# Will this change to a Trainium2 kernel pass its check?

The kernel runs 3 model parts in a row (pythia, gemma, granited) on the 8 cores of one Trainium2 chip. It is written with Tile and Bass and kept as a source tree under src/, which a build step joins into one file. The check builds it, runs it in the instruction-level simulator with the race detector on, and compares the outputs with a reference. The source before the change passes.

## The change

~~~diff
--- a/src/common/rows.py
+++ b/src/common/rows.py
@@ -24,11 +24,6 @@
             nc.gpsimd.tensor_copy(self.select[:, b, ROWS * b : ROWS * (b + 1)], first[:])
     def scatter(self, window, out, parts, key=None):
         window.scatter(out, parts, "R (S i) b f -> S (R i) b f", key)
-    def send_first(self, window, out, parts, key):
-        window.send(lambda rank: [
-            (owner, out[ROWS * rank : ROWS * (rank + 1), 2 * j : 2 * j + 2, :], parts[32 * j + ROWS * owner : 32 * j + ROWS * (owner + 1)])
-            for owner in range(2) for j in range(4)
-        ], 1, out, parts, lambda rank: 0 if rank > 1 else 4 * CORES, key)
     def add_parts(self, ps, received):
         for _ in grouped(self.nc, ps[:], 2, lambda b, j: (self.select[:, b, :], received[:, 2 * j + b, :])):
             pass
--- a/src/gemma/plan.py
+++ b/src/gemma/plan.py
@@ -13,7 +13,7 @@
     "kv_all": area(161.5, 4, "p_out", "g_mid"),
     "x_rows": area(165.5, 2.25, "p_out", "g_mid"),
     "tables": area(167.75, 4, "p_out", "g_mid"),
-    "sums": area(171.75, 2.75, "p_out", "r2e"),
+    "sums": area(171.75, 2.75, "p_out", "r1e"),
     "w_gu0": area(0, 27, "g_attn", "g_mid"),
     "recv_o": area(27, 18, "g_attn", "g_mid"),
     "part_o": area(45, 9, "g_attn", "g_mid"),
@@ -28,32 +28,31 @@
     "q_work": area(193, 4, "g_attn", "g_mid"),
     "junk": area(147.5, 5, "g_attn"),
     "xT_first": area(188.5, 4.5, "p_out", "g_attn"),
-    "small": area(198.5, 8.25, "g_attn", "r2e"),
-    "hid0": area(152.5, 4.5, "g_mid", "r1e"),
-    "hid1": area(157, 4.5, "g_mid", "r1e"),
+    "small": area(198.5, 8.25, "g_attn", "r1e"),
+    "hid0": area(152.5, 4.5, "g_mid", "r0e"),
+    "hid1": area(157, 4.5, "g_mid", "r1d"),
     "w_gu1": area(77.5, 27, "g_up"),
     "w_gu2": area(27, 27, "g_up", "g_rows"),
-    "w_down0": area(0, 10.25, "g_up", "r0d"),
-    "w_down1": area(10.25, 10.25, "g_up", "r1b"),
-    "w_down2": area(104.75, 10.25, "g_up", "r1e"),
-    "w_down3": area(115, 10.25, "g_up", "r1e"),
+    "w_down0": area(0, 10.25, "g_up", "r0c"),
+    "w_down1": area(10.25, 10.25, "g_up", "r0e"),
+    "w_down2": area(104.5, 10.25, "g_up", "r1d"),
+    "w_down3": area(114.75, 10.25, "g_up", "r1d"),
     "recv0": area(82.5, 4.5, "g_down", "r2e"),
     "recv1": area(58.5, 4.5, "g_rows", "r2e"),
-    "recv2": area(63, 4.5, "r0b", "r2e"),
-    "recv3": area(67.5, 4.5, "r0b", "r2e"),
-    "part": area(87, 5.75, "g_down", "r1e"),
+    "recv2": area(63, 4.5, "r0b", "r1e"),
+    "recv3": area(67.5, 4.5, "r0b", "r1e"),
+    "part": area(87, 7, "g_down", "r1e"),
     "o_mine": area(169.5, 2.25, "g_down", "r2e"),
-    "work": area(92.75, 3.5, "g_down", "r2e"),
-    "first": area(100.25, 4.5, "g_down", "r2e"),
-    "y1_3": area(13, 4.5, "r2a", "r2e"),
+    "work": area(94, 3.75, "g_down", "r1e"),
+    "y1_3": area(13, 4.5, "r1a", "r2e"),
     "acc": banks(0, 4, "p_out", "g_up"),
     "turned": banks(4, 2, "p_out", "g_up"),
     "short": banks(6, 2, "p_out", "g_up"),
     "gate": banks(6, 2, "g_up", "g_rows"),
     "up": banks(4, 2, "g_up", "g_rows"),
     "acc_beside": banks(0, 2, "g_down", "r2b"),
-    "turned_beside": banks(2, 1, "g_down", "r2e"),
-    "short_beside": banks(3, 1, "g_down", "r2e"),
+    "turned_beside": banks(2, 1, "g_down", "r2b"),
+    "short_beside": banks(3, 1, "g_down", "r2b"),
 }
 SCRATCH = {
     "junk": {"junk": 1}, "q_work": {"by_cos": 1, "by_sin": 1, "rotated": 4},
@@ -72,7 +71,7 @@
         "h2T0": ("h2T0", [P, NCH // 2, CORES, DS]),
         "h2T1": ("h2T1", [P, NCH // 2, CORES, DS]),
     }, arrivals=3 * NCH, counted=True),
-    "end0": Spec({"recv0": ("recv0", [P, CORES, DS])}, 7, counted=True, wait=True),
+    "end0": Spec({"recv0": ("recv0", [P, CORES, DS])}, 5, counted=True),
     "end1": Spec({"recv1": ("recv1", [P, CORES, DS])}, 6, counted=True),
 }
 
--- a/src/gemma/stage_attention.py
+++ b/src/gemma/stage_attention.py
@@ -16,7 +16,8 @@
     "rd": oproj.step_rd, "h": oproj.step_h, "th2": oproj.step_th2, "he": oproj.step_he, "hx": oproj.step_hx,
     "w": up.step_w, "u": up.step_u, "g": up.step_g, "gm": up.step_gm,
     "add_one_to_gains": add_one_to_gains, "take_x_rows": take_x_rows, "mid": up.enter_mid,
-    "rows": lambda L: L.open_window("rows"), "settle": lambda L: L.exchange.settle(1),
+    "rows": lambda L: L.open_window("rows"),
+    "warm": lambda L, n: L.consts.warm_up(L.acc([P, 512]), n), "settle": lambda L: L.exchange.settle(1),
 }
 STEPS = """
 sq0 rs0 rp0 kve0 kvx0 settle tx10 sq1 tx11 xe10 xe11 tx12 rs1
@@ -26,8 +27,8 @@
 od06 o07 th1 od04 k3 oc07 mm1 px01 ex1 v3 pn1 rq2 qa3 kve3 kvx3 add_one_to_gains rk2 tq2 tp1 q3 pe1 qe2 tk2 a1
 ke2 rq3 me1 s2 o10 th2 o11 ap0 oc11 mm2 od10 ex2 tq3 o12 o13 ya0 od12 qe3 pn2 ts0 oc13 yg0 o14
 o15 ra0 tp2 rk3 rb0 oc15 o16 o17 px10 oc17 x10 pe2 tk3 od14 yc0 a2 od16 me2 tz0 ke3 px11 o20 rc0
-s3 rd0 od20 o21 o22 h0 oc21 o23 th3 o24 th20 mm3 o25 he0 od24 ex3 hx0 pn3 tp3 o26 pe3 od26 oc23
-o27 oc25 a3 oc27 ap1 me3 px21 o30 ya1 o31 oc31 ts1 o32 ra1 yg1 o33 rb1 od22 oc33 x11 px20 o34
+s3 rd0 od20 o21 o22 h0 oc21 o23 th3 o24 th20 mm3 o25 warm4 he0 od24 ex3 hx0 pn3 tp3 o26 pe3 warm2 od26 oc23
+o27 oc25 a3 oc27 ap1 me3 px21 o30 ya1 o31 oc31 ts1 o32 warm3 ra1 yg1 o33 rb1 od22 oc33 x11 px20 o34
 o35 od30 yc1 od32 tz1 px30 mid w00 rc1 rd1 h1 g00 oc35 th21 u00 he1 hx1 o36 od36 ap2 ya2 ts2 o37 ra2
 gm00 w01 rb2 oc37 od34 yg2 px31 x12 yc2 tz2 u01 rc2 rd2 h2 w02 th22 g02 w10 he2 hx2 ap3 g10 g01
 gm01 u10 ya3 ts3 w11 ra3 yg3 rb3 x13 u11 yc3 g11 tz3 u02 rc3 rd3 h3 w12 gm02 gm10 th23 w20 he3
--- a/src/gemma/stage_down.py
+++ b/src/gemma/stage_down.py
@@ -1,30 +1,16 @@
 from src.common.handover import Output
 from src.common.names import ALU, BF16, CORES, F32, P
 from src.common.norms import square_sum
-from src.common.pe import accumulate, copy_in_turn, grouped
+from src.common.pe import accumulate, copy_in_turn
 from src.gemma.config import DS, MJ, NCH, TC
 from src.gemma.oproj import power, row_mean, row_sum
 from src.gemma.stage_up import run_later
-PARTS = 5
-FIRST = 32
-def place_part(L):
-    L.pieces += 1
-    L.exchange.settle_key(("part", L.pieces - PARTS))
-    return L.pieces, L.place("part", [P, 2, DS], BF16, bufs=PARTS)
-def project_first(L, h):
-    if h == 0:
-        L.part["first"] = place_part(L)
-    ps, columns = L.acc([P, DS]), slice(h * DS, (h + 1) * DS)
-    for _ in grouped(L.nc, ps[:], MJ, lambda k, j: (L.hid[0][:, k, 0, 0:FIRST], L.w_down[j][:, k, columns])):
-        pass
-    copy_in_turn(L.nc, h)(L.part["first"][1][:, h, :], ps[:])
-def exchange_first(L):
-    number, part = L.part["first"]
-    L.layout.send_first(L.end0, L.first, part, ("part", number))
 def project_down(L, c, b):
     nc = L.nc
     if b % 2 == 0:
-        L.part[c, b // 2] = place_part(L)
+        L.pieces += 1
+        L.exchange.settle_key(("part", L.pieces - 6))
+        L.part[c, b // 2] = L.pieces, L.place("part", [P, 2, DS], BF16, bufs=6)
     ps = L.acc([P, DS])
     columns = slice(b % 2 * DS, (b % 2 + 1) * DS)
     accumulate(nc, ps[:], [(L.hid[c // 2][:, k, c % 2, :], L.w_down[b // 2][:, k, columns]) for k in range(MJ)])
@@ -32,34 +18,30 @@
 def exchange_piece(L, c, n):
     number, part = L.part[c, n]
     L.layout.scatter(L.end[c], L.t[f"recv{c}"][:, 2 * n : 2 * n + 2, :], part[:], ("part", number))
-def sum_rows(L, c, received=None):
+def sum_rows(L, c):
     nc = L.nc
     L.ps_y2[c] = L.short([P, DS])
-    L.layout.add_parts(L.ps_y2[c], received or L.t[f"recv{c}"])
+    L.layout.add_parts(L.ps_y2[c], L.t[f"recv{c}"])
     L.st_mine[2, c] = L.shelf("work").tile("ss2", [P, 1], F32, bufs=2)
     squares = L.shelf("work").tile("squares", [P, DS], BF16, bufs=2)
     square_sum(nc, squares[:], L.ps_y2[c][:], L.st_mine[2, c][:])
-    L.y2[c] = L.shelf("work").tile("y2", [P, DS], F32, bufs=2)
-    nc.vector.tensor_tensor(L.y2[c][:], L.ps_y2[c][:], L.gains[:, 2, :], ALU.mult)
-def row_norm(L, c, out=None):
+def row_norm(L, c):
     total = row_sum(L, L.st_mine[2, c])
     r3 = L.shelf("work").tile("r3", [P, 1], F32, bufs=2)
     row_mean(L, r3, total)
+    y2 = L.shelf("work").tile("y2", [P, DS], F32, bufs=2)
+    L.nc.vector.tensor_tensor(y2[:], L.ps_y2[c][:], L.gains[:, 2, :], ALU.mult)
     power(L, r3)
-    out = out or L.o_mine[:, c, :]
-    L.nc.vector.scalar_tensor_tensor(out, L.y2[c][:], r3[:], L.x1[:, c, :], ALU.mult, ALU.add)
-def sum_first(L):
-    sum_rows(L, 0, L.first)
-def norm_first(L):
-    L.o_first = L.shelf("sums").tile("o_first", [P, DS], BF16)
-    row_norm(L, 0, L.o_first[:])
-def finish_first(L):
-    L.layout.gather(L.end[1], L.y.tile, L.o_first[:])
+    L.nc.vector.scalar_tensor_tensor(
+        L.o_mine[:, c, :], y2[:], r3[:], L.x1[:, c, :], ALU.mult, ALU.add
+    )
 def rows_at(L, c):
-    return (L.first, L.t["recv0"], L.t["recv1"], L.t.get("y1_3"))[c]
+    return (L.y.tile, L.t["recv0"], L.t["recv1"], L.t.get("y1_3"))[c]
 def finish(L, c):
-    window = (L.end0, L.end0, L.end1, L.end.get(NCH))[c]
-    L.layout.send_to_root(window, rows_at(L, c)[:], L.o_mine[:, c, :])
+    if c:
+        L.layout.send_to_root(L.end[c - 1 if c < NCH - 1 else NCH], rows_at(L, c)[:], L.o_mine[:, c, :])
+    else:
+        L.layout.gather(L.end[1], rows_at(L, c), L.o_mine[:, c, :])
 def store(L, c):
     tile = rows_at(L, c)
     Output(L, tile).store(slice(c * TC, (c + 1) * TC), tile[:].rearrange("t b f -> t (b f)"))
@@ -67,9 +49,7 @@
     L.beside, L.pieces, L.end = "_beside", 0, {}
     L.o_mine = L.place("o_mine", [P, NCH, DS], BF16)
     L.exchange.settle()
-    L.tile("first", [P, CORES, DS], BF16, "first")
-    L.nc.gpsimd.memset(L.first[:], 0.0)
-    L.open_window("end0", L.first)
+    L.open_window("end0")
     L.end[0] = L.end0
 def open_second(L):
     L.arena.enter("g_rows")
@@ -86,8 +66,7 @@
         step = lambda do: lambda *numbers: do(self.L, *numbers)
         return {
             "D": step(project_down), "X": step(exchange_piece), "S": step(sum_rows), "N": step(row_norm),
-            "F": step(finish), "Y": step(store), "O": step(open_second), "U": step(run_later), "E": step(project_first),
-            "T": step(exchange_first), "A": step(sum_first), "B": step(norm_first), "C": step(finish_first),
+            "F": step(finish), "Y": step(store), "O": step(open_second), "U": step(run_later),
         }
     def place(self, n):
         names = ("y1_3",) if n else ("recv2", "recv3")
--- a/src/granited/attend.py
+++ b/src/granited/attend.py
@@ -69,5 +69,5 @@
             mt[64 * d : 64 * d + 64].rearrange("p t (h n) -> p t h n", h=2),
             a[:, d], b[:, d], op=ALU.add,
         )
-    L.mix = L.gather("mix", mt[:].rearrange("p t b -> p (t b)"), "mt")
+    L.mix = L.gather(f"mix{l}", mt[:].rearrange("p t b -> p (t b)"), "mt")
 
--- a/src/granited/layer.py
+++ b/src/granited/layer.py
@@ -25,10 +25,10 @@
     def load_early(self):
         self.program.rank_on("gpsimd")
         self.w = self.stream.follow("granited", all_loads(self))
-        self.w.until((0, "q0"))
+        self.w.until((0, "gu2"))
         self.tables = Tables(self)
     def build_early(self):
-        self.w.until((0, "q1"))
+        self.w.until((0, "d0"))
 def pick_rows(L, by_column, scale, out):
     junk = L.small("junk", [128, 32], F32)
     L.nc.vector.scalar_tensor_tensor(
--- a/src/granited/mlp.py
+++ b/src/granited/mlp.py
@@ -34,7 +34,7 @@
     nc.vector.scalar_tensor_tensor(hid[:], ga[:], L.rr, gu[:, 128:256], op0=ALU.mult, op1=ALU.mult)
     ht = L.source("ht", [128, 128], BF16, DMA_ALIGN)
     nc.vector.transpose(ht[:], hid[:].rearrange("p (f t) -> p t f", t=4))
-    L.hid = L.gather_rows("hid", ht[:], "ht")
+    L.hid = L.gather_rows(f"hid{l}", ht[:], "ht")
 def down_proj(L, l):
     hid, y = L.hid, L.psum()
     for t in range(2):
--- a/src/granited/plan.py
+++ b/src/granited/plan.py
@@ -3,8 +3,11 @@
 from src.common.names import CORES, P
 from src.granited.config import B
 AREAS = {
-    "gathered0": area(77.5, 5, "r0b", "r2e"),
-    "gathered1": area(152.5, 4, "r2a", "r2e"),
+    "gathered0": area(77.5, 5, "r0b", "r1a"),
+    "gathered1": area(8, 5, "r1a", "r2a"),
+    "gathered2": area(28.5, 3, "r1a", "r2e"),
+    "gathered3": area(144.5, 1, "r1a", "r2e"),
+    "gathered4": area(152.5, 4, "r1a", "r2e"),
     "table32": area(151.5, 0.75, "g_up", "r2e"),
     "consts": area(72, 5, "g_up", "r2e"),
     "kt": area(127.5, 8.25, "g_down", "r2a"),
@@ -14,19 +17,18 @@
     "warming": banks(0, 1, "r1a", "r2e"),
 }
 PAGES = {
-    "g_up": {0: "k0 58.5 k1 54 kv 63 q0 67.5"},
-    "g_down": {0: "q1 77.5 v0 147.5 v1 20.5 o0 161.5 o1 165.5 gu0 174.5 gu1 182.5 gu2 190.5 d0 96.25"},
+    "g_up": {0: "k0 58.5 k1 54 kv 63 q0 67.5 v0 147.5 v1 20.5 o0 161.5 o1 165.5 gu0 174.5 gu1 182.5 gu2 190.5"},
+    "g_down": {0: "q1 77.5 d0 98"},
     "r0a": {0: "gu3 40.5 d1 24.5 d2 136.5 d3 140.5", 1: "k0 48.5"},
     "r0b": {1: "k1 54"},
     "r0c": {1: "kv 147.5 q0 20.5"},
-    "r0d": {1: "q1 161.5 v0 165.5"},
-    "r0e": {1: "v1 0 o0 4 o1 174.5 gu0 182.5 gu1 190.5 gu2 40.5"},
-    "r1a": {1: "gu3 136.5 d0 96.25 d1 24.5 d2 48.5 d3 54", 2: "k0 178.5"},
-    "r1b": {2: "k1 147.5 kv 20.5 q0 161.5"},
-    "r1c": {2: "q1 8 v0 165.5 v1 0"},
+    "r0d": {1: "q1 161.5 v0 165.5 v1 0 o0 4"},
+    "r0e": {1: "o1 174.5 gu0 182.5 gu1 190.5 gu2 40.5"},
+    "r1a": {1: "gu3 136.5 d0 98 d1 24.5 d2 48.5 d3 54", 2: "k0 178.5"},
+    "r1b": {2: "k1 147.5 kv 20.5 q0 161.5 q1 77.5"},
+    "r1c": {2: "v0 165.5 v1 0"},
     "r1d": {2: "o0 4 o1 174.5"},
-    "r1e": {2: "gu0 182.5 gu1 190.5 gu2 40.5 d0 136.5 d1 140.5"},
-    "r2a": {2: "gu3 115 d2 107 d3 156.5"},
+    "r1e": {2: "gu0 114.75 gu1 182.5 gu2 190.5 gu3 40.5 d0 136.5 d1 140.5 d2 104.5 d3 156.5"},
 }
 LAST_USE = {"kv": "a", "q": "a", "v": "b", "o": "c", "gu": "d", "d": "e"}
 def pages(stage):
@@ -38,12 +40,14 @@
         tag = key.rstrip("0123456789")
         last = (f"r{l - 1}e" if l else "g_down") if tag == "k" else f"r{l}{LAST_USE[tag]}"
         AREAS[f"{key}_{l}"] = area(at, 8 if tag == "gu" else 4, stage, last)
-def gathered(n, names):
-    for name in names.split():
-        shape = [B, CORES, 256] if name == "last" else [P, CORES, 4 * B if name == "hid" else 2 * B]
-        yield name, (f"gathered{n}", shape)
+def gathered(*names_of):
+    for n, names in names_of:
+        for name in names.split():
+            shape = [B, CORES, 256] if name == "last" else [P, CORES, 4 * B if name.startswith("hid") else 2 * B]
+            yield name, (f"gathered{n}", shape)
+FIRST = dict(gathered((0, "mix0 xm0 hid0 xa1")))
+REST = dict(gathered((1, "mix1 xm1 hid1 xa2"), (2, "mix2 hid2"), (3, "xm2"), (4, "last")))
 WINDOWS = {
-    "gathers0": Spec(dict(gathered(0, "mix xm hid xa")), 11 + 8, counted=True),
-    "gathers1": Spec(dict(gathered(1, "last")), 2, counted=True, wait=True),
+    "gathers0": Spec(FIRST, len(FIRST) + 8, counted=True), "gathers1": Spec(REST, len(REST) + 1, counted=True)
 }
 
--- a/src/granited/stage_decoder.py
+++ b/src/granited/stage_decoder.py
@@ -8,16 +8,18 @@
 from src.granited.project import alloc_keys, prep_keys, project_kv, project_q
 from src.granited.residual import Residual, first_x
 LN_EXP, TANH = "natural_log_exp_and_others", "exp_and_others"
-INPUT = "E0 E1 T rope keys0 keys1 keys2 keys3 O U1 A mark loads_behind L8 B C U2 r0a begin first L5"
+INPUT = (
+    "D00 D01 X00 rope D02 D03 X01 D04 D05 X02 D06 D07 X03 keys0 keys1 keys2 keys3 O U1 S0 N0 F0 U2 "
+    "r0a begin first Y0 L5"
+)
 ORDERS = (
-    "kv q score r0b open0 L1 soft D00 turn mix r0c L2 tanh D01 X00 D10 D11 X10 D20 D21 X20 input out "
-    "r0d L2 D30 D31 X30 D02 D03 X01 D12 gate_up silu r0e L3 D13 X11 D04 D05 X02 D22 D23 down loads_behind L3 "
-    "exchange_behind X21 ahead send next0 next1 D06 D07 X03 next2 next3",
-    "r1a L6 kv q score r1b L3 soft D32 turn mix r1c L3 tanh D33 X31 D14 D15 X12 S0 D24 N0 out r1d L2 D25 X22 D34 D35 X32 "
-    "D16 gate_up exchange_behind F0 silu r1e L5 D17 X13 D26 D27 X23 D36 S1 D37 X33 N1 down ahead send "
-    "next0 next1 next2 next3 S2 w2 N2",
-    "r2a open1 L3 kv exchange_behind F1 F2 q score r2b soft S3 turn mix tanh N3 w18 r2c out F3 w12 r2d gate_up silu "
-    "stores_behind Y0 Y1 Y2 Y3 w10 r2e down",
+    "kv q score r0b open0 L1 soft D10 turn mix r0c L2 tanh D11 X10 D20 D21 X20 D30 D31 X30 input out "
+    "r0d L4 D12 D13 X11 D14 D15 X12 gate_up silu r0e L1 D22 D23 D32 D33 D16 down loads_behind L3 exchange_behind "
+    "X21 X31 ahead send D17 X13 next0 next1 next2 next3",
+    "r1a open1 L6 kv q score r1b L4 soft D24 turn mix r1c L2 tanh S1 D25 X22 N1 D34 D35 X32 out r1d L2 D26 D27 X23 "
+    "D36 D37 X33 gate_up exchange_behind F1 silu r1e L8 S2 w2 N2 w12 down ahead send next0 next1 next2 next3 S3 w2 N3",
+    "r2a kv exchange_behind F2 F3 q score r2b soft w4 turn mix tanh w18 r2c out w12 r2d gate_up silu stores_behind "
+    "Y1 Y2 Y3 w10 r2e down",
 )
 def begin(L, y):
     L.nc.scalar.preload_act_table_set(LN_EXP)
@@ -29,9 +31,9 @@
     L.open_window(f"gathers{n}", *before.place(n))
     before.use(n, getattr(L, f"gathers{n}"))
 def out(L, l):
-    L.x = L.residual.send("xm", out_proj(L, l))[:]
+    L.x = L.residual.send(f"xm{l}", out_proj(L, l))[:]
 def send(L, l):
-    L.x = L.residual.send("xa", L.y)[:]
+    L.x = L.residual.send(f"xa{l + 1}", L.y)[:]
 def ahead(L):
     alloc_keys(L)
     L.nc.scalar.preload_act_table_set(LN_EXP)
@@ -41,7 +43,6 @@
         stages = {f"r{l}{part}": (lambda stage: lambda: L.arena.enter(stage))(f"r{l}{part}") for part in "abcde"}
         run_script(order, {
             **stages, **before.words(), "L": lambda n: L.w.some(n),
-            "mark": lambda: setattr(L, "arrived", L.nc.tensor.nop()),
             "loads_behind": lambda: wait_behind(L, L.nc.sync, L.arrived),
             "exchange_behind": lambda: wait_behind(L, L.nc.gpsimd, L.arrived),
             "stores_behind": lambda: wait_behind(L, L.nc.sync, L.nc.gpsimd.nop()),
~~~

## Review

The first question is how the areas of src/gemma/plan.py are laid out before the change, with their offsets, sizes and lifetimes.

~~~text
$ cat -n src/gemma/plan.py | sed -n '1,80p'
1	from src.common.arena import area, banks
2	from src.common.exchange import Spec
3	from src.common.names import CORES, P
4	from src.gemma.config import DS, NCH, TC
5	AREAS = {
6	    "w_k": area(97.5, 4.5, "p_out", "g_attn"),
7	    "w_v": area(102, 4.5, "p_out", "g_attn"),
8	    "w_q": area(106.5, 9, "p_out", "g_attn"),
9	    "w_o": area(115.5, 9, "p_out", "g_mid"),
10	    "rotary": area(124.5, 2, "p_out", "g_mid"),
11	    "gain_row": area(152.5, 4.5, "p_out", "g_attn"),
12	    "gain_a": area(157, 4.5, "p_out", "g_attn"),
13	    "kv_all": area(161.5, 4, "p_out", "g_mid"),
14	    "x_rows": area(165.5, 2.25, "p_out", "g_mid"),
15	    "tables": area(167.75, 4, "p_out", "g_mid"),
16	    "sums": area(171.75, 2.75, "p_out", "r2e"),
17	    "w_gu0": area(0, 27, "g_attn", "g_mid"),
18	    "recv_o": area(27, 18, "g_attn", "g_mid"),
19	    "part_o": area(45, 9, "g_attn", "g_mid"),
20	    "xT": area(57.5, 13.5, "g_attn"),
21	    "qT": area(71, 2, "g_attn", "g_mid"),
22	    "kT": area(73, 2, "g_attn", "g_mid"),
23	    "kv_mine": area(75, 2, "g_attn", "g_mid"),
24	    "h2T0": area(127.5, 9, "g_attn", "g_up"),
25	    "h2T1": area(136.5, 9, "g_attn", "g_rows"),
26	    "act": area(145.5, 2, "g_attn", "g_rows"),
27	    "a_work": area(174.5, 14, "g_attn", "g_mid"),
28	    "q_work": area(193, 4, "g_attn", "g_mid"),
29	    "junk": area(147.5, 5, "g_attn"),
30	    "xT_first": area(188.5, 4.5, "p_out", "g_attn"),
31	    "small": area(198.5, 8.25, "g_attn", "r2e"),
32	    "hid0": area(152.5, 4.5, "g_mid", "r1e"),
33	    "hid1": area(157, 4.5, "g_mid", "r1e"),
34	    "w_gu1": area(77.5, 27, "g_up"),
35	    "w_gu2": area(27, 27, "g_up", "g_rows"),
36	    "w_down0": area(0, 10.25, "g_up", "r0d"),
37	    "w_down1": area(10.25, 10.25, "g_up", "r1b"),
38	    "w_down2": area(104.75, 10.25, "g_up", "r1e"),
39	    "w_down3": area(115, 10.25, "g_up", "r1e"),
40	    "recv0": area(82.5, 4.5, "g_down", "r2e"),
41	    "recv1": area(58.5, 4.5, "g_rows", "r2e"),
42	    "recv2": area(63, 4.5, "r0b", "r2e"),
43	    "recv3": area(67.5, 4.5, "r0b", "r2e"),
44	    "part": area(87, 5.75, "g_down", "r1e"),
45	    "o_mine": area(169.5, 2.25, "g_down", "r2e"),
46	    "work": area(92.75, 3.5, "g_down", "r2e"),
47	    "first": area(100.25, 4.5, "g_down", "r2e"),
48	    "y1_3": area(13, 4.5, "r2a", "r2e"),
49	    "acc": banks(0, 4, "p_out", "g_up"),
50	    "turned": banks(4, 2, "p_out", "g_up"),
51	    "short": banks(6, 2, "p_out", "g_up"),
52	    "gate": banks(6, 2, "g_up", "g_rows"),
53	    "up": banks(4, 2, "g_up", "g_rows"),
54	    "acc_beside": banks(0, 2, "g_down", "r2b"),
55	    "turned_beside": banks(2, 1, "g_down", "r2e"),
56	    "short_beside": banks(3, 1, "g_down", "r2e"),
57	}
58	SCRATCH = {
59	    "junk": {"junk": 1}, "q_work": {"by_cos": 1, "by_sin": 1, "rotated": 4},
60	    "a_work": {
61	        "s": 2, "prob": 2, "probT": 2, "mix_mine": 2, "yg": 2, "junk_y": 1, "h2": 1, "h2_left": 1, "x1t": 3,
62	        "neg_max": 3, "sums": 3, "inv": 3, "st": 4, "su": 4, "r1": 4, "r2": 4,
63	    },
64	}
65	WINDOWS = {
66	    "pair": Spec({
67	        "kv_all": ("kv_all", [P, NCH, 2, 2, TC]),
68	        "x_rows": ("x_rows", [P, NCH, DS]),
69	    }, arrivals=2 * NCH, counted=True, wait=True),
70	    "rows": Spec({
71	        "recv_o": ("recv_o", [P, NCH, CORES, DS]),
72	        "h2T0": ("h2T0", [P, NCH // 2, CORES, DS]),
73	        "h2T1": ("h2T1", [P, NCH // 2, CORES, DS]),
74	    }, arrivals=3 * NCH, counted=True),
75	    "end0": Spec({"recv0": ("recv0", [P, CORES, DS])}, 7, counted=True, wait=True),
76	    "end1": Spec({"recv1": ("recv1", [P, CORES, DS])}, 6, counted=True),
77	}
~~~

The areas before the change were shown, for instance sums until r2e and recv1 from g_rows to r2e. The question here is how the arena treats areas that overlap and areas that end.

~~~text
$ cat -n src/common/arena.py | sed -n '1,80p'
1	from itertools import combinations
2	from typing import NamedTuple
3	import concourse.bass as bass
4	from src.common.names import F32, P, size_of
5	KB = 1024
6	SBUF_BYTES = 831 * 256
7	BANK = 2048
8	PSUM_BYTES = 8 * BANK
9	DMA_ALIGN = 256
10	class Area(NamedTuple):
11	    start: int
12	    size: int
13	    first: str
14	    last: str
15	    banks: bool = False
16	    def meets(self, other):
17	        return self.start < other.start + other.size and other.start < self.start + self.size
18	def area(start_kb, size_kb, first, last=None):
19	    return Area(int(start_kb * KB), int(size_kb * KB), first, last or first)
20	def banks(start, count, first, last=None):
21	    return Area(start * BANK, count * BANK, first, last or first, banks=True)
22	class Arena:
23	    def __init__(self, tc, stages, plans):
24	        self.tc, self.order = tc, {stage: n for n, stage in enumerate(stages)}
25	        self.areas = {(owner, name): a for owner, plan in plans.items() for name, a in plan.items()}
26	        self.now, self.stage = 0, stages[0]
27	        self.check()
28	    def check(self):
29	        for who, a in self.areas.items():
30	            assert a.start + a.size <= (PSUM_BYTES if a.banks else SBUF_BYTES), f"area {who} ends too high"
31	        sbuf = {who: a for who, a in self.areas.items() if not a.banks}
32	        for (x, a), (y, b) in combinations(sbuf.items(), 2):
33	            together = self.order[a.first] <= self.order[b.last] and self.order[b.first] <= self.order[a.last]
34	            assert not (together and a.meets(b)), (
35	                f"areas {x} and {y} are live together and share bytes; free then: "
36	                + str(self.free(max(a.first, b.first, key=self.order.get)))
37	            )
38	    def free(self, stage):
39	        n, at, gaps = self.order[stage], 0, []
40	        live = [a for a in self.areas.values() if not a.banks and self.order[a.first] <= n <= self.order[a.last]]
41	        for a in sorted(live) + [Area(SBUF_BYTES, 0, stage, stage)]:
42	            if a.start > at:
43	                gaps.append((at / KB, (a.start - at) / KB))
44	            at = max(at, a.start + a.size)
45	        return gaps
46	    def __enter__(self):
47	        self._sb = self.tc.tile_pool(name="arena", bufs=1)
48	        self._ps = self.tc.tile_pool(name="banks", bufs=1, space=bass.MemoryType.PSUM)
49	        self.sb, self.ps = self._sb.__enter__(), self._ps.__enter__()
50	        return self
51	    def __exit__(self, *args):
52	        self._ps.__exit__(*args)
53	        self._sb.__exit__(*args)
54	    def enter(self, stage):
55	        assert self.order[stage] >= self.now, stage
56	        self.now, self.stage = self.order[stage], stage
57	    def tile(self, owner, name, shape, dtype, at, bufs):
58	        a = self.areas[owner, name]
59	        assert self.order[a.first] <= self.now <= self.order[a.last], f"{owner}'s area {name} is not live"
60	        slot = -(-size_of(shape, dtype) // BANK) * BANK if a.banks else size_of(shape, dtype)
61	        assert at + bufs * slot <= a.size, f"{owner}'s area {name} is too small"
62	        place = f"{owner}_{name}_{at}"
63	        pool = self.ps if a.banks else self.sb
64	        return pool.tile(list(shape), dtype, name=place, tag=place, bufs=bufs, offset=a.start + at)
65	class Places:
66	    def __init__(self, arena, owner):
67	        self.arena, self.owner, self.shelves = arena, owner, {}
68	    def place(self, area, shape, dtype, at=0, bufs=1):
69	        assert at % 32 == 0, (area, at)
70	        return self.arena.tile(self.owner, area, shape, dtype, at, bufs)
71	    def bank(self, area, shape=(P, 512), dtype=F32, n=0):
72	        return self.arena.tile(self.owner, area, shape, dtype, n * BANK, 1)
73	    def ring(self, area, shape, dtype=F32):
74	        return self.arena.tile(self.owner, area, shape, dtype, 0, self.arena.areas[self.owner, area].size // BANK)
75	    def shelf(self, area):
76	        if area not in self.shelves:
77	            self.shelves[area] = Shelf(self, area)
78	        return self.shelves[area]
79	class Shelf:
80	    def __init__(self, places, area):
~~~

The lines of src/gemma/plan.py gave the areas and windows, but not how a window counts. The question here is how src/common/exchange.py turns arrivals, counted and wait into semaphores and waits.

~~~text
$ cat -n src/common/exchange.py | sed -n '1,80p'
1	from typing import NamedTuple
2	import concourse.bass as bass
3	from concourse.libnrt import PhysicalAddress, get_dma_mask_from_physical, logical_to_physical_core_id
4	from src.common.names import CORES, ENG, GROUP
5	from src.common.order import no_dep
6	GATHER = "R p f -> S p R f"
7	SCATTER = "R p S f -> S p R f"
8	RING = 64
9	IN_FLIGHT = 6
10	DMA_ENGINES = 16
11	class Spec(NamedTuple):
12	    buffers: dict
13	    arrivals: int
14	    counted: bool = False
15	    wait: bool = False
16	    @property
17	    def slots(self):
18	        return self.arrivals + (IN_FLIGHT if self.counted else 0)
19	class Exchange:
20	    def __init__(self, tc):
21	        self.tc, self.nc = tc, tc.nc
22	        self.sent = []
23	        self.seen = []
24	        self.windows = 0
25	    def open(self, name, buffers, slots, counted=False, wait=False):
26	        self.windows += 1
27	        return Window(self, name, buffers, slots, counted, wait)
28	    def settle(self, left=0):
29	        while len(self.sent) > left:
30	            self.wait_sent(0)
31	    def settle_key(self, key):
32	        for i in reversed(range(len(self.sent))):
33	            if self.sent[i][4] == key:
34	                self.wait_sent(i)
35	    def wait_sent(self, i):
36	        window, slot, n, source, _ = self.sent.pop(i)
37	        window.cc.wait_inc(slot, n, acquire_for_writing=[source], block_collective=True)
38	        window.free_sent.append(slot)
39	class Window:
40	    def __init__(self, exchange, name, buffers, slots, counted, wait):
41	        self.exchange, self.counted = exchange, counted
42	        every = [b[:] for b in buffers]
43	        sems = RING if exchange.windows == 1 else slots
44	        self.block = exchange.tc.collective(replica_groups=GROUP, sems=sems, shared_outs=every, stream=name)
45	        self.cc = self.block.__enter__()
46	        self.free, self.free_sent = list(self.cc.sems)[-slots:], []
47	        if wait:
48	            self.cc.wait_entry_barrier(synchronizes=every)
49	            self.close()
50	    def close(self):
51	        if self.block:
52	            self.block.__exit__(None, None, None)
53	            self.block = None
54	    def slot(self):
55	        return self.free.pop(0)
56	    def sent_slot(self):
57	        if not self.counted:
58	            return None
59	        self.exchange.settle(IN_FLIGHT - 1)
60	        return self.free_sent.pop() if self.free_sent else self.slot()
61	    def gather(self, out, in_, pattern, key=None, **sizes):
62	        self._broadcast("repeat", out, in_, pattern, key, sizes)
63	    def scatter(self, out, in_, pattern, key=None, **sizes):
64	        self._broadcast("rearrange", out, in_, pattern, key, sizes)
65	    def _broadcast(self, form, out, in_, pattern, key, sizes):
66	        sent, recv = self.sent_slot(), self.slot()
67	        inc = self.cc.remote_dma_broadcast_einops(
68	            out, in_, remote_sem=recv, local_sem=sent, sizes=sizes or None, **{form: pattern}
69	        )
70	        self.close()
71	        self.exchange.seen.append(self.cc.wait_inc(recv, inc, acquire=[out]).ins)
72	        if self.counted:
73	            n = self.exchange.nc.gpsimd.remote_dma_broadcast_local_sem_inc
74	            self.exchange.sent.append((self, sent, n, in_, key))
75	        else:
76	            self.exchange.seen.append(self.cc.last_trigger.ins)
77	    def send(self, moves_of, engines, out, source, arrivals, key=None):
78	        sent, recv = self.sent_slot(), self.slot()
79	        ends = set()
80	        for arm in self.exchange.tc.SwitchCoreId([ENG.Pool], n=128):
~~~

Some areas of granited, the third model part, are not yet seen. The question here is which stages, pages and windows src/granited/plan.py holds before the change, and how pages become areas.

~~~text
$ cat -n src/granited/plan.py | sed -n '1,60p'
1	from src.common.arena import area, banks
2	from src.common.exchange import Spec
3	from src.common.names import CORES, P
4	from src.granited.config import B
5	AREAS = {
6	    "gathered0": area(77.5, 5, "r0b", "r2e"),
7	    "gathered1": area(152.5, 4, "r2a", "r2e"),
8	    "table32": area(151.5, 0.75, "g_up", "r2e"),
9	    "consts": area(72, 5, "g_up", "r2e"),
10	    "kt": area(127.5, 8.25, "g_down", "r2a"),
11	    "small": area(31.5, 9, "r0a", "r2e"),
12	    "products": banks(4, 4, "g_up", "r2e"),
13	    "keys": banks(4, 4, "g_down", "r2e"),
14	    "warming": banks(0, 1, "r1a", "r2e"),
15	}
16	PAGES = {
17	    "g_up": {0: "k0 58.5 k1 54 kv 63 q0 67.5"},
18	    "g_down": {0: "q1 77.5 v0 147.5 v1 20.5 o0 161.5 o1 165.5 gu0 174.5 gu1 182.5 gu2 190.5 d0 96.25"},
19	    "r0a": {0: "gu3 40.5 d1 24.5 d2 136.5 d3 140.5", 1: "k0 48.5"},
20	    "r0b": {1: "k1 54"},
21	    "r0c": {1: "kv 147.5 q0 20.5"},
22	    "r0d": {1: "q1 161.5 v0 165.5"},
23	    "r0e": {1: "v1 0 o0 4 o1 174.5 gu0 182.5 gu1 190.5 gu2 40.5"},
24	    "r1a": {1: "gu3 136.5 d0 96.25 d1 24.5 d2 48.5 d3 54", 2: "k0 178.5"},
25	    "r1b": {2: "k1 147.5 kv 20.5 q0 161.5"},
26	    "r1c": {2: "q1 8 v0 165.5 v1 0"},
27	    "r1d": {2: "o0 4 o1 174.5"},
28	    "r1e": {2: "gu0 182.5 gu1 190.5 gu2 40.5 d0 136.5 d1 140.5"},
29	    "r2a": {2: "gu3 115 d2 107 d3 156.5"},
30	}
31	LAST_USE = {"kv": "a", "q": "a", "v": "b", "o": "c", "gu": "d", "d": "e"}
32	def pages(stage):
33	    for l, words in PAGES[stage].items():
34	        words = words.split()
35	        yield from ((l, key, float(at)) for key, at in zip(words[::2], words[1::2]))
36	for stage in PAGES:
37	    for l, key, at in pages(stage):
38	        tag = key.rstrip("0123456789")
39	        last = (f"r{l - 1}e" if l else "g_down") if tag == "k" else f"r{l}{LAST_USE[tag]}"
40	        AREAS[f"{key}_{l}"] = area(at, 8 if tag == "gu" else 4, stage, last)
41	def gathered(n, names):
42	    for name in names.split():
43	        shape = [B, CORES, 256] if name == "last" else [P, CORES, 4 * B if name == "hid" else 2 * B]
44	        yield name, (f"gathered{n}", shape)
45	WINDOWS = {
46	    "gathers0": Spec(dict(gathered(0, "mix xm hid xa")), 11 + 8, counted=True),
47	    "gathers1": Spec(dict(gathered(1, "last")), 2, counted=True, wait=True),
48	}
~~~

The order of words decides which engine meets which wait first. The question here is what the words of src/granited/stage_decoder.py do, in particular mark, loads_behind and exchange_behind.

~~~text
$ cat -n src/granited/stage_decoder.py | sed -n '1,75p'
1	from src.common.handover import Output
2	from src.common.names import BF16
3	from src.common.order import behind, run_script, see_all
4	from src.common.pe import copy_in_turn, transposes
5	from src.granited.attend import mix, scores, softmax, turn
6	from src.granited.config import B, LAYERS
7	from src.granited.mlp import down_proj, gate_up, gather_hid, out_proj
8	from src.granited.project import alloc_keys, prep_keys, project_kv, project_q
9	from src.granited.residual import Residual, first_x
10	LN_EXP, TANH = "natural_log_exp_and_others", "exp_and_others"
11	INPUT = "E0 E1 T rope keys0 keys1 keys2 keys3 O U1 A mark loads_behind L8 B C U2 r0a begin first L5"
12	ORDERS = (
13	    "kv q score r0b open0 L1 soft D00 turn mix r0c L2 tanh D01 X00 D10 D11 X10 D20 D21 X20 input out "
14	    "r0d L2 D30 D31 X30 D02 D03 X01 D12 gate_up silu r0e L3 D13 X11 D04 D05 X02 D22 D23 down loads_behind L3 "
15	    "exchange_behind X21 ahead send next0 next1 D06 D07 X03 next2 next3",
16	    "r1a L6 kv q score r1b L3 soft D32 turn mix r1c L3 tanh D33 X31 D14 D15 X12 S0 D24 N0 out r1d L2 D25 X22 D34 D35 X32 "
17	    "D16 gate_up exchange_behind F0 silu r1e L5 D17 X13 D26 D27 X23 D36 S1 D37 X33 N1 down ahead send "
18	    "next0 next1 next2 next3 S2 w2 N2",
19	    "r2a open1 L3 kv exchange_behind F1 F2 q score r2b soft S3 turn mix tanh N3 w18 r2c out F3 w12 r2d gate_up silu "
20	    "stores_behind Y0 Y1 Y2 Y3 w10 r2e down",
21	)
22	def begin(L, y):
23	    L.nc.scalar.preload_act_table_set(LN_EXP)
24	    L.tables.take_x(y)
25	    L.residual = Residual(L)
26	def wait_behind(L, engine, inst):
27	    behind(L.tc, engine.nop().ins, inst.ins, "leave the DMA engines to the gather")
28	def open_window(L, n, before):
29	    L.open_window(f"gathers{n}", *before.place(n))
30	    before.use(n, getattr(L, f"gathers{n}"))
31	def out(L, l):
32	    L.x = L.residual.send("xm", out_proj(L, l))[:]
33	def send(L, l):
34	    L.x = L.residual.send("xa", L.y)[:]
35	def ahead(L):
36	    alloc_keys(L)
37	    L.nc.scalar.preload_act_table_set(LN_EXP)
38	def run(L, before):
39	    alloc_keys(L)
40	    for l, order in enumerate((INPUT + " " + ORDERS[0], *ORDERS[1:])):
41	        stages = {f"r{l}{part}": (lambda stage: lambda: L.arena.enter(stage))(f"r{l}{part}") for part in "abcde"}
42	        run_script(order, {
43	            **stages, **before.words(), "L": lambda n: L.w.some(n),
44	            "mark": lambda: setattr(L, "arrived", L.nc.tensor.nop()),
45	            "loads_behind": lambda: wait_behind(L, L.nc.sync, L.arrived),
46	            "exchange_behind": lambda: wait_behind(L, L.nc.gpsimd, L.arrived),
47	            "stores_behind": lambda: wait_behind(L, L.nc.sync, L.nc.gpsimd.nop()),
48	            "begin": lambda: begin(L, before.y), "open": lambda n: open_window(L, n, before),
49	            "w": lambda *digits: L.consts.warm_up(L.bank("warming"), int("".join(map(str, digits)))),
50	            "keys": lambda n: prep_keys(L, l, n), "next": lambda n: prep_keys(L, l + 1, n),
51	            "rope": lambda: L.tables.rope(L.psum()), "first": lambda: first_x(L),
52	            "kv": lambda: project_kv(L, l), "q": lambda: project_q(L, l), "score": lambda: scores(L, l),
53	            "soft": lambda: softmax(L, l), "turn": lambda: turn(L, l), "mix": lambda: mix(L, l),
54	            "tanh": lambda: L.nc.scalar.preload_act_table_set(TANH), "input": lambda: L.residual.load(L.tables.x_own),
55	            "out": lambda: out(L, l), "gate_up": lambda: gate_up(L, l), "silu": lambda: gather_hid(L, l),
56	            "ahead": lambda: ahead(L), "down": lambda: down_proj(L, l), "send": lambda: send(L, l),
57	        }, nc=L.nc)
58	    see_all(L.tc, L.nc.sync, [*L.stream.seen, *L.exchange.seen])
59	    finish(L, L.residual.last(L.y))
60	def finish(L, res):
61	    nc = L.nc
62	    o = L.small("osb", [B, 128, 2], BF16)
63	    for t in range(2):
64	        ps = L.ring("products", [B, 128], BF16)
65	        transposes(nc, [(ps[:], res[:, 32 * t : 32 * t + 32])], L.ident[:])
66	        copy_in_turn(nc, t + 1)(o[:, :, t], ps[:])
67	    y = Output(L, L.gather("last", o[:].rearrange("b q t -> b (q t)"), "o"))
68	    y.store(slice(None), y.tile[:].rearrange("b r n -> b (r n)"), by_all=True, queue=nc.scalar)
69	    L.exchange.settle()
~~~

The change rewrites part of the down stage of gemma. The question here is what src/gemma/stage_down.py holds.

~~~text
$ cat -n src/gemma/stage_down.py | sed -n '1,80p'
1	from src.common.handover import Output
2	from src.common.names import ALU, BF16, CORES, F32, P
3	from src.common.norms import square_sum
4	from src.common.pe import accumulate, copy_in_turn, grouped
5	from src.gemma.config import DS, MJ, NCH, TC
6	from src.gemma.oproj import power, row_mean, row_sum
7	from src.gemma.stage_up import run_later
8	PARTS = 5
9	FIRST = 32
10	def place_part(L):
11	    L.pieces += 1
12	    L.exchange.settle_key(("part", L.pieces - PARTS))
13	    return L.pieces, L.place("part", [P, 2, DS], BF16, bufs=PARTS)
14	def project_first(L, h):
15	    if h == 0:
16	        L.part["first"] = place_part(L)
17	    ps, columns = L.acc([P, DS]), slice(h * DS, (h + 1) * DS)
18	    for _ in grouped(L.nc, ps[:], MJ, lambda k, j: (L.hid[0][:, k, 0, 0:FIRST], L.w_down[j][:, k, columns])):
19	        pass
20	    copy_in_turn(L.nc, h)(L.part["first"][1][:, h, :], ps[:])
21	def exchange_first(L):
22	    number, part = L.part["first"]
23	    L.layout.send_first(L.end0, L.first, part, ("part", number))
24	def project_down(L, c, b):
25	    nc = L.nc
26	    if b % 2 == 0:
27	        L.part[c, b // 2] = place_part(L)
28	    ps = L.acc([P, DS])
29	    columns = slice(b % 2 * DS, (b % 2 + 1) * DS)
30	    accumulate(nc, ps[:], [(L.hid[c // 2][:, k, c % 2, :], L.w_down[b // 2][:, k, columns]) for k in range(MJ)])
31	    copy_in_turn(nc, b)(L.part[c, b // 2][1][:, b % 2, :], ps[:])
32	def exchange_piece(L, c, n):
33	    number, part = L.part[c, n]
34	    L.layout.scatter(L.end[c], L.t[f"recv{c}"][:, 2 * n : 2 * n + 2, :], part[:], ("part", number))
35	def sum_rows(L, c, received=None):
36	    nc = L.nc
37	    L.ps_y2[c] = L.short([P, DS])
38	    L.layout.add_parts(L.ps_y2[c], received or L.t[f"recv{c}"])
39	    L.st_mine[2, c] = L.shelf("work").tile("ss2", [P, 1], F32, bufs=2)
40	    squares = L.shelf("work").tile("squares", [P, DS], BF16, bufs=2)
41	    square_sum(nc, squares[:], L.ps_y2[c][:], L.st_mine[2, c][:])
42	    L.y2[c] = L.shelf("work").tile("y2", [P, DS], F32, bufs=2)
43	    nc.vector.tensor_tensor(L.y2[c][:], L.ps_y2[c][:], L.gains[:, 2, :], ALU.mult)
44	def row_norm(L, c, out=None):
45	    total = row_sum(L, L.st_mine[2, c])
46	    r3 = L.shelf("work").tile("r3", [P, 1], F32, bufs=2)
47	    row_mean(L, r3, total)
48	    power(L, r3)
49	    out = out or L.o_mine[:, c, :]
50	    L.nc.vector.scalar_tensor_tensor(out, L.y2[c][:], r3[:], L.x1[:, c, :], ALU.mult, ALU.add)
51	def sum_first(L):
52	    sum_rows(L, 0, L.first)
53	def norm_first(L):
54	    L.o_first = L.shelf("sums").tile("o_first", [P, DS], BF16)
55	    row_norm(L, 0, L.o_first[:])
56	def finish_first(L):
57	    L.layout.gather(L.end[1], L.y.tile, L.o_first[:])
58	def rows_at(L, c):
59	    return (L.first, L.t["recv0"], L.t["recv1"], L.t.get("y1_3"))[c]
60	def finish(L, c):
61	    window = (L.end0, L.end0, L.end1, L.end.get(NCH))[c]
62	    L.layout.send_to_root(window, rows_at(L, c)[:], L.o_mine[:, c, :])
63	def store(L, c):
64	    tile = rows_at(L, c)
65	    Output(L, tile).store(slice(c * TC, (c + 1) * TC), tile[:].rearrange("t b f -> t (b f)"))
66	def begin(L):
67	    L.beside, L.pieces, L.end = "_beside", 0, {}
68	    L.o_mine = L.place("o_mine", [P, NCH, DS], BF16)
69	    L.exchange.settle()
70	    L.tile("first", [P, CORES, DS], BF16, "first")
71	    L.nc.gpsimd.memset(L.first[:], 0.0)
72	    L.open_window("end0", L.first)
73	    L.end[0] = L.end0
74	def open_second(L):
75	    L.arena.enter("g_rows")
76	    L.y = Output.place(L, "y1", [P, CORES, DS])
77	    L.open_window("end1", L.y.tile)
78	    L.end[1] = L.end1
79	class Beside:
80	    def __init__(self, L):
~~~

The lines gave the arena check, the page lists and the piece counter with settle_key. With 6 buffers, 16 pieces need piece n-6 sent before piece n. The hazards are the acc ring under the warm words and recv0 rewritten by F1. Hazard on the acc ring: warm takes a tile of it between the o words. The question here is which tiles the o, oc and od steps of src/gemma/oproj.py take and when they read them.

~~~text
$ cat -n src/gemma/oproj.py | sed -n '1,80p'
1	from src.common.exchange import GATHER
2	from src.common.names import ALU, BF16, CORES, F32, P
3	from src.common.norms import inverse_root_pool, mean_plus_eps, square_sum
4	from src.common.pe import accumulate, product, transposes
5	from src.common.rows import ROWS
6	from src.gemma.config import D, DS, EPS
7	def step_o(L, c, b):
8	    ps = L.ps_y[c, b] = L.acc([P, DS])
9	    accumulate(L.nc, ps[:], [
10	        (L.mix_mine[c][:, half, :], L.w_o[half][:, b * DS : (b + 1) * DS]) for half in range(2)
11	    ])
12	def o_part(L, c):
13	    if c not in L.part_o:
14	        L.exchange.settle_key(("part_o", c - 2))
15	        L.part_o[c] = L.place("part_o", [P, CORES, DS], BF16, bufs=2)
16	    return L.part_o[c]
17	def step_od(L, c, b):
18	    L.nc.vector.tensor_copy(o_part(L, c)[:, b, :], L.ps_y[c, b][:])
19	def step_oc(L, c, b):
20	    L.nc.scalar.copy(o_part(L, c)[:, b, :], L.ps_y[c, b][:])
21	def step_px(L, c, half):
22	    blocks = slice(4 * half, 4 * half + 4)
23	    L.layout.scatter(L.rows, L.recv_o[:, c, blocks, :], L.part_o[c][:, blocks, :], ("part_o", c))
24	def row_sum(L, sums):
25	    total = L.turned([P, 1], F32)
26	    L.layout.row_sums(total, sums)
27	    return total
28	def row_mean(L, r, total):
29	    mean_plus_eps(L.nc, r[:], total[:], D, EPS)
30	def power(L, r):
31	    inverse_root_pool(L.nc, r[:], r[:], L.consts.columns[-0.5][:])
32	def step_ap(L, c):
33	    L.ps_sum[c] = L.short([P, DS])
34	    L.layout.add_parts(L.ps_sum[c], L.recv_o[:, c])
35	def step_ya(L, c):
36	    L.st_mine[0, c] = L.scratch("st", [P, 1], F32)
37	    junk = L.scratch("junk_y", [P, DS], BF16)
38	    square_sum(L.nc, junk[:], L.ps_sum[c][:], L.st_mine[0, c][:])
39	def step_yg(L, c):
40	    L.yg[c] = L.scratch("yg", [P, DS], F32)
41	    L.nc.vector.tensor_tensor(L.yg[c][:], L.ps_sum[c][:], L.gains[:, 0, :], ALU.mult)
42	def step_ts(L, c):
43	    L.total[0, c] = row_sum(L, L.st_mine[0, c])
44	def step_ra(L, c):
45	    L.r1[c] = L.scratch("r1", [P, 1], F32)
46	    row_mean(L, L.r1[c], L.total[0, c])
47	def step_rb(L, c):
48	    power(L, L.r1[c])
49	def step_x1(L, c):
50	    L.nc.vector.scalar_tensor_tensor(
51	        L.x1[:, c, :], L.yg[c][:], L.r1[c][:], L.x_rows[:, c, :], ALU.mult, ALU.add
52	    )
53	def step_yc(L, c):
54	    L.st_mine[1, c] = L.scratch("su", [P, 1], F32)
55	    junk = L.scratch("junk_y", [P, DS], BF16)
56	    square_sum(L.nc, junk[:], L.x1[:, c, :], L.st_mine[1, c][:])
57	def step_tz(L, c):
58	    L.total[1, c] = row_sum(L, L.st_mine[1, c])
59	def step_rc(L, c):
60	    L.r2[c] = L.scratch("r2", [P, 1], F32)
61	    row_mean(L, L.r2[c], L.total[1, c])
62	def step_rd(L, c):
63	    power(L, L.r2[c])
64	def step_h(L, c):
65	    L.h2[c] = L.scratch("h2", [P, DS], BF16)
66	    L.nc.vector.scalar_tensor_tensor(
67	        L.h2[c][:], L.x1[:, c, :], L.r2[c][:], L.gains[:, 1, :], ALU.mult, ALU.mult
68	    )
69	    L.h2_left[c] = L.scratch("h2_left", [P, 2, CORES, ROWS], BF16)
70	    left = L.h2[c][:, 2 * P :].rearrange("p (m o f) -> p m o f", m=2, o=1)
71	    own = L.layout.own_block[:].rearrange("p (m b f) -> p m b f", m=1, f=1)
72	    shape = [P, 2, CORES, ROWS]
73	    L.nc.vector.tensor_tensor(
74	        L.h2_left[c][:], left.to_broadcast(shape), own.to_broadcast(shape), ALU.mult
75	    )
76	def step_th2(L, c):
77	    tp = L.ps_h[c] = L.turned([P, 2, P])
78	    transposes(L.nc, [(tp[:, j, :], L.h2[c][:, j * P : (j + 1) * P]) for j in range(2)], L.ident[:])
79	    left = L.ps_left[c] = L.short([P, 2, ROWS])
80	    for m in range(2):
~~~

send_to_root and gather are called from stage_down.py, but their bodies have not been seen. The question here is what src/common/rows.py writes, from whom and with which arrivals.

~~~text
$ cat -n src/common/rows.py | sed -n '1,60p'
1	from src.common.names import ALU, AXX, BF16, CORES, F32, P
2	from src.common.pe import grouped, product
3	ROWS = P // CORES
4	class RowLayout:
5	    def __init__(self, nc, shelf, others, ident):
6	        self.nc = nc
7	        ident32 = others.tile("ident32", [P, P], F32)
8	        self.select = shelf.tile("select", [P, 2, 2 * ROWS], BF16)
9	        self.same_row = shelf.tile("same_row", [P, P], F32)
10	        self.row_of = others.tile("row_of", [P, ROWS], BF16)
11	        self.own_block = others.tile("own_block", [P, CORES], F32)
12	        nc.gpsimd.tensor_copy(ident32[:], ident[:])
13	        first = others.tile("first", [P, ROWS], F32)
14	        nc.vector.tensor_reduce(first[:], ident32[:].rearrange("p (r i) -> p i r", i=ROWS), axis=AXX, op=ALU.add)
15	        by_block = ident32[:].rearrange("p (r i) -> p r i", i=ROWS)
16	        nc.vector.tensor_reduce(self.own_block[:], by_block, axis=AXX, op=ALU.add)
17	        nc.vector.tensor_copy(self.row_of[:], first[:])
18	        nc.vector.tensor_copy(
19	            self.same_row[:].rearrange("p (b i) -> p b i", i=ROWS),
20	            first[:].unsqueeze(1).to_broadcast([P, CORES, ROWS]),
21	        )
22	        nc.gpsimd.memset(self.select[:], 0.0)
23	        for b in range(2):
24	            nc.gpsimd.tensor_copy(self.select[:, b, ROWS * b : ROWS * (b + 1)], first[:])
25	    def scatter(self, window, out, parts, key=None):
26	        window.scatter(out, parts, "R (S i) b f -> S (R i) b f", key)
27	    def send_first(self, window, out, parts, key):
28	        window.send(lambda rank: [
29	            (owner, out[ROWS * rank : ROWS * (rank + 1), 2 * j : 2 * j + 2, :], parts[32 * j + ROWS * owner : 32 * j + ROWS * (owner + 1)])
30	            for owner in range(2) for j in range(4)
31	        ], 1, out, parts, lambda rank: 0 if rank > 1 else 4 * CORES, key)
32	    def add_parts(self, ps, received):
33	        for _ in grouped(self.nc, ps[:], 2, lambda b, j: (self.select[:, b, :], received[:, 2 * j + b, :])):
34	            pass
35	    def row_sums(self, total, sums):
36	        product(self.nc, total[:], self.same_row[:], sums[:])
37	    def gather(self, window, out, mine):
38	        window.gather(out, mine, "R (b i) f -> S (R i) b f", b=CORES)
39	    def send_to_root(self, window, out, mine):
40	        window.send(lambda rank: [
41	            (0, out[ROWS * rank : ROWS * (rank + 1), b, :], mine[ROWS * b : ROWS * (b + 1), :])
42	            for b in range(CORES)
43	        ], 1, out, mine, lambda rank: 0 if rank else CORES * CORES)
~~~

o22 is copied by od22, long after o26, and o23 and o25 are copied by oc23 and oc25 after warm4. Between warm4 and od24 stands he0, and between warm2 and oc23 stands od26. The question here is on which engines the steps th2, he and hx of src/gemma/oproj.py run, since they precede the copies that free acc slots.

~~~text
$ cat -n src/gemma/oproj.py | sed -n '76,115p'
76	def step_th2(L, c):
77	    tp = L.ps_h[c] = L.turned([P, 2, P])
78	    transposes(L.nc, [(tp[:, j, :], L.h2[c][:, j * P : (j + 1) * P]) for j in range(2)], L.ident[:])
79	    left = L.ps_left[c] = L.short([P, 2, ROWS])
80	    for m in range(2):
81	        product(L.nc, left[:, m, :], L.h2_left[c][:, m].rearrange("p b f -> p (b f)"), L.layout.row_of[:])
82	def step_he(L, c):
83	    L.exchange.settle_key(("x1t", c - 3))
84	    L.x1t[c] = L.scratch("x1t", [P, DS], BF16)
85	    L.nc.scalar.copy(L.x1t[c][:, : 2 * P], L.ps_h[c][:].rearrange("p j t -> p (j t)"))
86	    L.x1t_ready[c] = L.nc.scalar.copy(
87	        L.x1t[c][:, 2 * P :], L.ps_left[c][:].rearrange("p m i -> p (m i)")
88	    )
89	def step_hx(L, c):
90	    L.rows.gather(L.t[f"h2T{c // 2}"][:, c % 2], L.x1t[c][:], GATHER, ("x1t", c))
91	def h2_tile(L, k, first, n):
92	    b, j = divmod(k, 2)
93	    at_ = ROWS * (CORES * j + b) if k < 2 * CORES else 2 * P + ROWS * (k - 2 * CORES)
94	    return L.t[f"h2T{first // 2}"][:, first % 2 : first % 2 + n, :, at_ : at_ + ROWS]
~~~

step_he copies on the scalar engine. The names xm and xa with a layer number go through Residual. The question here is how src/granited/residual.py uses the name, and how long xa1 in gathered0 is read, since q1_2 takes bytes of gathered0 at r1b.

~~~text
$ cat -n src/granited/residual.py | sed -n '1,75p'
1	from src.common.arena import DMA_ALIGN
2	from src.common.names import ACTF, ALU, BF16, F32
3	from src.common.pe import accumulate, product
4	from src.granited.config import B
5	class Residual:
6	    def __init__(self, L):
7	        self.L = L
8	    def _add_half(self, out, y):
9	        self.L.nc.vector.scalar_tensor_tensor(out, y, 0.5, self.x[:], op0=ALU.mult, op1=ALU.add)
10	    def load(self, xs):
11	        L = self.L
12	        ps = L.psum()
13	        for t in range(2):
14	            product(L.nc, ps[:, 32 * t : 32 * t + 32], xs[:, t::2], L.ident[0:B, 0:B])
15	        self.x = L.small("resid", [128, 64], F32, bufs=2)
16	        L.nc.vector.tensor_copy(self.x[:], ps[:, 0:64])
17	    def send(self, name, y):
18	        L = self.L
19	        pay = L.source("pay", [128, 64], BF16, DMA_ALIGN)
20	        self._add_half(pay[:], y)
21	        got = L.gather_rows(name, pay[:], "pay")
22	        x = L.small("resid", [128, 64], F32, bufs=2)
23	        self._add_half(x[:], y)
24	        self.x = x
25	        return got
26	    def last(self, y):
27	        out = self.L.small("lastx", [128, 64], BF16)
28	        self._add_half(out[:], y)
29	        return out
30	def take(L, x, which, l):
31	    nc, xg, sq = L.nc, L.small("xg", [128, 16, B], BF16), L.small("sq", [128, 16, B], BF16)
32	    gain = L.tables.gains[:, which, l, :].unsqueeze(2).to_broadcast([128, 16, B])
33	    for half in (slice(0, 8), slice(8, 16)):
34	        nc.vector.tensor_tensor(xg[:, half], x[:, half], gain[:, half], op=ALU.mult)
35	    nc.scalar.activation(sq[:], x, ACTF.Square)
36	    L.xg, L.sq = xg, sq
37	def sum_squares(L):
38	    ss = L.psum()[:, 0:B]
39	    accumulate(L.nc, ss, [(L.consts.ones[:], L.sq[:, j]) for j in range(16)])
40	    return ss
41	def first_x(L):
42	    ps = L.psum()
43	    for j in range(16):
44	        product(L.nc, ps[:, B * j : B * j + B], L.tables.x_all[:, j::16], L.ident[0:B, 0:B])
45	        L.arrived = L.arrived if j else L.nc.tensor.nop()
46	    take(L, ps[:].rearrange("p (j b) -> p j b", b=B), 0, 0)
~~~

Residual keeps its sum in small, so gathered0 is free after r1a. New hazard: gu0_0 and gu1_0 now load in g_up over a_work, where step_he puts x1t, the source of the hx sends. Does src/gemma/stage_up.py settle those sends before the loads?

~~~text
$ cat -n src/gemma/stage_up.py | sed -n '1,75p'
1	from src.common.names import ACTF, ALU, BF16, CORES, P
2	from src.common.pe import accumulate
3	from src.common.relay import relay
4	from src.gemma.config import JG, KD, MJ, TC
5	from src.gemma.oproj import h2_tile
6	def tokens(ps):
7	    return ps[:].rearrange("p c (s i) -> p c s i", s=CORES)
8	def pairs(L, m, g, i, first, n):
9	    w = L.w_gu[g][:, :, m, :].rearrange("p k (f i) -> p k i f", i=JG)
10	    return [(w[:, k, i, :], h2_tile(L, k, first, n)) for k in range(KD)]
11	def project_up(L, key, m, g, i, first, n):
12	    ps = L.ps_u[key, m] = L.acc([P, n, TC])
13	    accumulate(L.nc, tokens(ps), pairs(L, m, g, i, first, n))
14	def gelu(L, key, n):
15	    L.act[key] = L.place("act", [P, n, TC], BF16, bufs=4)
16	    L.nc.scalar.activation(L.act[key][:], L.ps_u[key, 0][:], ACTF.Gelu_apprx_tanh)
17	def multiply_up(L, key, g, i, first, n):
18	    L.nc.vector.tensor_tensor(
19	        L.hid[first // 2][:, JG * g + i, first % 2 : first % 2 + n, :], L.act[key][:],
20	        L.ps_u[key, 1][:], ALU.mult,
21	    )
22	def step_w(L, c, i):
23	    project_up(L, (c, i), 0, 0, i, c, 1)
24	def step_u(L, c, i):
25	    project_up(L, (c, i), 1, 0, i, c, 1)
26	def step_g(L, c, i):
27	    gelu(L, (c, i), 1)
28	def step_gm(L, c, i):
29	    multiply_up(L, (c, i), 0, i, c, 1)
30	FIRST = [(1, h, i) for h in range(2) for i in range(JG)] + [(2, 0, i) for i in range(JG)]
31	LATER = ([(2, 1, 0)], [(2, 1, 1), (2, 1, 2)])
32	def gate_up_units(L, name, units):
33	    n = len(units)
34	    gate, up = ([L.ring(bank, [P, 2, TC]) for _ in range(min(n, 2))] for bank in ("gate", "up"))
35	    act = [L.place("act", [P, 2, TC], BF16, bufs=4) for _ in gate]
36	    def products(u):
37	        g, h, i = units[u]
38	        return [(tokens(ps[u % 2]), pairs(L, m, g, i, 2 * h, 2)) for m, ps in enumerate((gate, up))]
39	    def multiply(u):
40	        g, h, i = units[u]
41	        return L.nc.vector.tensor_tensor(L.hid[h][:, JG * g + i], act[u % 2][:], up[u % 2][:], ALU.mult)
42	    def tiles(pe, acted, multiplied):
43	        done = {(pe, 2 * n): [*gate, *up], (acted, n): [*gate, *act], (multiplied, n): [*up, *act]}
44	        weights = {g: u + 1 for u, (g, _, _) in enumerate(units)}
45	        halves = {h: u + 1 for u, (_, h, _) in enumerate(units)}
46	        for g, u in weights.items():
47	            done.setdefault((pe, 2 * u), []).append(L.w_gu[g])
48	        for h, u in halves.items():
49	            done.setdefault((pe, 2 * u), []).append(L.t[f"h2T{h}"])
50	            done.setdefault((multiplied, u), []).append(L.hid[h])
51	        return done
52	    relay(
53	        L.tc, name, n, products, tiles=tiles, dve=multiply,
54	        act=lambda u: L.nc.scalar.activation(act[u % 2][:], gate[u % 2][:], ACTF.Gelu_apprx_tanh),
55	    )
56	def enter_mid(L):
57	    L.arena.enter("g_mid")
58	    L.hid = [L.place(f"hid{h}", [P, MJ, 2, TC], BF16) for h in range(2)]
59	def load(L):
60	    section = L.loads.until("gate_up1")
61	    L.stream.hold_section(section, L.x1t_ready[1], "leave the DMA engines to the exchanges of the first chunks")
62	    L.loads.until("gate_up2")
63	    L.loads.until("w_down3")
64	def run(L):
65	    with L.nc.named_scope("up1"):
66	        gate_up_units(L, "gate_up", FIRST)
67	def run_later(L, n):
68	    gate_up_units(L, f"gate_up{n}", LATER[n - 1])
~~~

Lines 59 to 63 of stage_up.py hold no settle: w_gu2 over part_o is likewise loaded before the settle in begin, and x1t under gu1_0 now joins it. How Tile orders the g_up loads behind the hx sends of x1t stays open. The internals of the entry barrier stay open too. The question here is whether the changed kernel passes the check.

## Verdict

1. The change moves gemma's down pieces earlier, drops the first-row path, opens gathers1 at r1a without wait, gives gathers own names, moves pages and adds warm words.
2. Bytes: arena.py lines 28 to 37 refuse live overlaps of areas that are not banks. Boundaries such as w_down2 at 104.5 and gathered0 77.5+5 before recv0 82.5 meet exactly; q1_2 takes 77.5 at r1b, and residual.py keeps its sum in small.
3. Arrivals: end0 has X00 to X03 and F1, 5; end1 X10 to X13, F0 and F2, 6; gathers0 4+8; gathers1 8 buffers and F3, 9.
4. Part slots: with 6 buffers each piece n-6 is sent before piece n is placed, for example piece 7 (D30) after X00.
5. Root buffers: recv0 is read by S0 before the root's mix0; F1 follows in r1d. S1 precedes F2, and y1_3 is placed when gathers1 opens.
6. Acc ring: at warm4 o22 to o25 hold four banks; od24 on vector needs nothing written after warm4. od26 or oc23 frees warm2; warm3 makes four with o22, o30, o32.
7. Weighs most, open: gu0_0 and gu1_0 load in g_up over a_work with x1t. hx2 settles the x1t send of chunk 0 (exchange.py line 59); x1t sends still unsettled after the attention steps settle in begin. w_gu2 over part_o stands in the same position before the change; Tile likely orders both. The entry barrier without wait is also open. Likely result: passes.

Forecast: passes.

## The check

~~~text
tile_stack_pythia_gemma_granited.py: 50 modules, 2478 lines
Relative error of output 0 in the simulator: 3.907e-03
Relative error of output 1 in the simulator: 6.517e-03
Relative error of output 2 in the simulator: 7.707e-03
1 passed
~~~

## What the pass rests on

The check passed, so the g_up loads over x1t and the windows without wait did not fail. The separate buffer gathered3 for xm2 is what this patch takes away. The question here is whether the race detector meets a remote write over mix2 while another core still reads it.

The change gives xm2 a buffer of its own in gathered3, beside mix2 in gathered2. A core sends its xm2 part as soon as its own out_proj is done, which shows that all mix2 parts were sent, but not that the peers have finished reading theirs. With the xm2 gather aimed at the mix2 buffer, a fast core can write there while the out_proj matmuls of a slow core still read it, and no semaphore orders the two. The kernel should fail with the race detector's RaceCondition on the mix2 bytes.

~~~diff
--- a/src/granited/stage_decoder.py
+++ b/src/granited/stage_decoder.py
@@ -31,7 +31,7 @@
     L.open_window(f"gathers{n}", *before.place(n))
     before.use(n, getattr(L, f"gathers{n}"))
 def out(L, l):
-    L.x = L.residual.send(f"xm{l}", out_proj(L, l))[:]
+    L.x = L.residual.send(f"xm{l}" if l < 2 else "mix2", out_proj(L, l))[:]
 def send(L, l):
     L.x = L.residual.send(f"xa{l + 1}", L.y)[:]
 def ahead(L):
~~~

The build should succeed and the run likely ends in a data race: a remote write of the second gather into mix2 on one core is not ordered with the PE reads of out_proj in layer 2 there.

~~~text
tile_stack_pythia_gemma_granited.py: 50 modules, 2478 lines
E   concourse.bass_interp.WorkerRaceCondition: Worker process crashed during simulation: 1 (exit code 1), 2 (exit code 1), 3 (exit code 1), 4 (exit code 1), 5 (exit code 1), 6 (exit code 1), 7 (exit code 1), 8 (exit code 1)
E   Worker 1 raised bass_rust.RaceCondition: Multi-core race on granited_gathered2_0_7768: prior op issued by core 0, current op issued by core 6 (detected on core 0)
E   WRITE(granited_gathered2_0_7768) without proper synchronization with prior op WRITE(granited_gathered2_0_7768) that updates collective_18_88 to 34, but this WRITE only waited on collective_18_88 >= 32.
E   Prior Instruction I-9305 :  PL RemoteDMABroadcastHostgenTriggerAnt wait:S[DVE_88]>=450 out=[dt.bfloat16@granited_gathered2_0_7768_set:[[512, 128], [1, 512]]] in=[dt.bfloat16@granited_small_3840_9299_set:[[64, 128], [1, 64]]] contiguous_bytes=128 remote_sem=138 remote_sem_name=collective_18_88 local_sem_update=SyncUpdate(sync_type='semaphore', id=137, ant_name='collective_17_88', update_mode='sem-add-imm', update_value=16, update_reg=None) src_stride_d=0 src_stride_i=262144 src_stride_j=0 dst_stride_s=128 dst_stride_i=262144 dst_stride_j=0 dim_i=128 dim_j=1 dst_shared=False cce=0 cce_dtype=0 replica_group_size=8 port_peer_only=False  layer=timed_kernel/mix
E   Current Instruction I-9367 :  PL RemoteDMABroadcastHostgenTriggerAnt wait:S[DVE_88]>=451 out=[dt.bfloat16@granited_gathered2_0_7768_set:[[512, 128], [1, 512]]] in=[dt.bfloat16@granited_small_5120_9365_set:[[64, 128], [1, 64]]] contiguous_bytes=128 remote_sem=139 remote_sem_name=collective_19_88 local_sem_update=SyncUpdate(sync_type='semaphore', id=131, ant_name='collective_11_88', update_mode='sem-add-imm', update_value=16, update_reg=None) src_stride_d=0 src_stride_i=2097152 src_stride_j=262144 dst_stride_s=4194304 dst_stride_i=262144 dst_stride_j=128 dim_i=16 dim_j=8 dst_shared=False cce=0 cce_dtype=0 replica_group_size=8 port_peer_only=False  layer=timed_kernel/out
E   Prior WRITE AP: PhysicalAccessPattern(ap=[[512, 128], [1, 64]], offset=0, dtype=dt.bfloat16, dynamic_ap_info=None, memref='granited_gathered2_0_7768', memsetref='granited_gathered2_0_7768_set', shape_register=None, bass_ap=None)
E   Current WRITE AP: PhysicalAccessPattern(ap=[[512, 16], [64, 8], [1, 64]], offset=49152, dtype=dt.bfloat16, dynamic_ap_info=None, memref='granited_gathered2_0_7768', memsetref='granited_gathered2_0_7768_set', shape_register=None, bass_ap=None)
E   Shadow view of prior WRITE:4631
E   Shadow view of current WRITE:4706
E   Prior Instruction Traceback:
E     File "test_sim_stack_pythia_gemma_granited.py", line 1161, in test_tile_stack_pythia_gemma_granited
E       _rtest()
E     File "test_sim_stack_pythia_gemma_granited.py", line 867, in test_tile_stack_pythia_gemma_granited
E       _ret = tile_stack_pythia_gemma_granited_kernel(tc, ins, outs)
E     File "src/main.py:15, in tile_stack_pythia_gemma_granited_kernel
E       schedule__run(program)
E     File "src/schedule.py:49, in schedule__run
E       granited_stage_decoder__run(granited, gemma_stage_down__Beside(gemma))
E     File "src/granited/stage_decoder.py:44, in granited_stage_decoder__run
E       common_order__run_script(order, {
E     File "src/common/order.py:13, in common_order__run_script
E       table[name](*args, *numbers)
E     File "src/granited/stage_decoder.py:54, in <lambda>
E       "soft": lambda: granited_attend__softmax(L, l), "turn": lambda: granited_attend__turn(L, l), "mix": lambda: granited_attend__mix(L, l),
E     File "src/granited/attend.py:58, in granited_attend__mix
E       granited_attend__gather_mix(L, l, mx)
E     File "src/granited/attend.py:72, in granited_attend__gather_mix
E       L.mix = L.gather(f"mix{l}", mt[:].rearrange("p t b -> p (t b)"), "mt")
E     File "src/granited/layer.py:15, in gather
E       getattr(self, window).gather(self.t[name][:], src, pattern, key, **sizes)
E     File "src/common/exchange.py:62, in gather
E       self._broadcast("repeat", out, in_, pattern, key, sizes)
E     File "src/common/exchange.py:67, in _broadcast
E       inc = self.cc.remote_dma_broadcast_einops(
E     File "concourse/tile.py", line 989, in remote_dma_broadcast_einops
E     File "concourse/bass.py", line 830, in remote_dma_broadcast_einops
E   Current Instruction Traceback:
E     File "test_sim_stack_pythia_gemma_granited.py", line 1161, in test_tile_stack_pythia_gemma_granited
...
E       trigger = self.tc.nc.gpsimd.remote_dma_broadcast_einops(
E     File "concourse/bass.py", line 830, in remote_dma_broadcast_einops
E   (The other workers' errors are in this exception's `raised`, and on stderr.)
1 failed
~~~

## Why

In src/granited/plan.py the changed windows put mix2 in gathered2 and xm2 in gathered3, so these two gathers of layer 2 write separate buffers. The changed kernel passed; with the xm2 gather aimed at mix2 the run ended in RaceCondition. That run bears out this separation alone: none isolates the loads over x1t, the windows opened without wait, or the part slots.

The try's forecast slipped at the conflicting access. It named PE reads of out_proj, but the printed error reports two writes, detected on core 0: core 0's mix gather updates collective_18_88 to 34, and core 6's gather from out only waited on collective_18_88 >= 32.

Separate buffers for one layer's mix and xm gathers stood in the versions that passed; sharing one in layer 2 failed.

Read before the verdict: src/gemma/plan.py:1-80, src/common/arena.py:1-80, src/common/exchange.py:1-80, src/granited/plan.py:1-60, src/granited/stage_decoder.py:1-75, src/gemma/stage_down.py:1-80, src/gemma/oproj.py:1-80, src/common/rows.py:1-60, src/gemma/oproj.py:76-115, src/granited/residual.py:1-75, src/gemma/stage_up.py:1-75.
